# Will this change to a Trainium2 kernel pass its check?

The kernel runs 3 model parts in a row (tinystar, lstm, stablelm) on the 8 cores of one Trainium2 chip. It is written with Tile and Bass and kept as a source tree under src/, which a build step joins into one file. The check builds it, runs it in the instruction-level simulator with the race detector on, and compares the outputs with a reference. The source before the change passes.

## The change

~~~diff
--- a/src/common/exchange.py
+++ b/src/common/exchange.py
@@ -2,18 +2,21 @@
 from concourse.libnrt import ArmIdentity, PhysicalAddress, logical_to_physical_core_id
 from concourse.replica_groups import get_dma_mask_from_physical
 from src.common.types import CORES, GROUP
-def route_to_first(arm):
-    rank = arm.logical % CORES
-    phys = logical_to_physical_core_id(arm.logical - rank, arm.node_id_4)
-    first = PhysicalAddress.from_phys(phys, arm.node_id_4)
-    return rank, first.pnc, first.rid, get_dma_mask_from_physical(arm.pa.phys, first.phys)
+def route(arm, to):
+    phys = logical_to_physical_core_id(arm.logical - arm.logical % CORES + to, arm.node_id_4)
+    target = PhysicalAddress.from_phys(phys, arm.node_id_4)
+    return target.pnc, target.rid, get_dma_mask_from_physical(arm.pa.phys, target.phys)
 def arriving_on_first():
     sums = {}
     for k in range(128):
-        rank, _, _, mask = route_to_first(arm := ArmIdentity(k, n=128))
-        sums.setdefault(arm.logical - rank, []).append(bin(mask).count("1"))
+        _, _, mask = route(arm := ArmIdentity(k, n=128), 0)
+        sums.setdefault(arm.logical - arm.logical % CORES, []).append(bin(mask).count("1"))
     (total,) = {sum(counts) for counts in sums.values()}
     return total
+def arriving_from_partner():
+    arms = [ArmIdentity(k, n=128) for k in range(128)]
+    (count,) = {bin(route(arm, arm.logical % CORES ^ 1)[2]).count("1") for arm in arms}
+    return count
 class Exchange:
     def __init__(self, core, outs=(), firsts=(), stream=None):
         self.core, self.outs, self.firsts, self.left = core, list(outs), list(firsts), len(outs) + len(firsts)
@@ -38,16 +41,34 @@
     def send_to_first(self, parts):
         cc = self.collective
         for arm in self.core.tc.SwitchCoreId([mybir.EngineType.Pool], n=128):
-            rank, pid, routing_id, mask = route_to_first(arm)
-            route = dict(pid=pid, routing_id=routing_id, dma_engine_mask=mask)
+            rank = arm.logical % CORES
+            pid, routing_id, mask = route(arm, 0)
             for n, mine in parts.items():
                 recv, local = cc.sems[2 * (len(self.outs) + n) : 2 * (len(self.outs) + n) + 2]
-                cc.remote_dma(self.firsts[n][1](rank), mine, remote_sem=recv, local_sem=local, **route)
+                at = dict(pid=pid, routing_id=routing_id, dma_engine_mask=mask)
+                cc.remote_dma(self.firsts[n][1](rank), mine, remote_sem=recv, local_sem=local, **at)
                 cc.wait_inc(local, bin(mask).count("1"), acquire_for_writing=[mine])
                 if rank == 0:
                     cc.wait_inc(recv, arriving_on_first(), acquire=[self.firsts[n][0]])
         for _ in parts:
             self._sent()
+class PairExchange:
+    def __init__(self, core, outs):
+        self.core, self.outs, self.left = core, list(outs), len(outs)
+        self.manager = core.tc.collective(replica_groups=GROUP, shared_outs=self.outs, sems=2 * self.left, stream="first", alternate_barrier_sems=True)
+        self.collective = self.manager.__enter__()
+    def send(self, mine, part):
+        cc = self.collective
+        recv, local = cc.sems[2 * part : 2 * part + 2]
+        for arm in self.core.tc.SwitchCoreId([mybir.EngineType.Pool], n=128):
+            pid, routing_id, mask = route(arm, arm.logical % CORES ^ 1)
+            cc.remote_dma(self.outs[part], mine, remote_sem=recv, local_sem=local, pid=pid, routing_id=routing_id, dma_engine_mask=mask)
+        sent = cc.wait_inc(local, arriving_from_partner(), acquire_for_writing=[mine])
+        arrived = cc.wait_inc(recv, arriving_from_partner(), acquire=[self.outs[part]])
+        self.left -= 1
+        if not self.left:
+            self.manager.__exit__(None, None, None)
+        return sent, arrived
 def store_on_first(core, engine, out, source):
     engine.dma_start(out=out, in_=source, cond=core.pid < 1)
 
--- a/src/common/plan.py
+++ b/src/common/plan.py
@@ -24,8 +24,9 @@
     *lstm.FIXED,
     *stablelm.FIXED,
 ])
-KEYS = lay(RING, [("ring", SLOT * SLOTS)])
+KEYS = lay(RING, [("ring", SLOT * (SLOTS + 1))])
 WORK = lay(KEYS, [("keys", 65536)])
+lay(RING + SLOT * SLOTS, tinystar.IN_RING, KEYS)
 lay(WORK, tinystar.WORK)
 lay(WORK, lstm.WORK + stablelm.WORK)
 GAP = RING + stablelm.GAP
--- a/src/common/ring.py
+++ b/src/common/ring.py
@@ -1,3 +1,3 @@
 SLOT = 9216
-SLOTS = 8
+SLOTS = 7
 
--- a/src/late.py
+++ b/src/late.py
@@ -1,7 +1,7 @@
 from src.stablelm.layer import Attention
 from src.tinystar import handover
 LATE = """
-    d0 r0 d1 k2  r1 p0 d2 k1  s r2 d3 k1 b1 b1  r3 b3 b1 b1 k2 b1 o d4 p2 r4 k4 d5 p3 r5 k4 b1  b1 p4 b1 b1
+    d0 r0 d1 k2  r1 p0 d2 k1  s r2 d3 k1 b1 b1  r3 b3 b1 b1 k2 b1 o d4 p2 r4 k4 d5 p3 r5 k3 b1  b1 p4 b1 b1
     b1 d6 m6 y b2 p5  d7 r7 p6 v c b1 p7
 """
 def late_layers(core, lstm, keys, angles, y0, outs):
--- a/src/loads.py
+++ b/src/loads.py
@@ -12,13 +12,16 @@
     kv1, q1, o1, up1, down1 = tinystar.loads(ins, 1)
     return [
         kv0, q0,
-        Gate("kv0"), o0, *up0, *down0[:2], kv1, *down0[2:], q1, *keys[:2],
-        Gate("kv1+"), o1, *up1, *down1, w_in, w_back, keys[2],
-        Gate("xt"), lstm_o, *keys[3:5], sq,
+        Gate("kv0"), o0, *up0, *down0,
+        Gate("h0"), kv1, q1, o1,
+        Gate("sums0"), up1[0],
+        Gate("kv1"), up1[1], *down1, w_in, w_back, keys[0],
+        Gate("h1"), *keys[1:4],
+        Gate("xt"), lstm_o, *keys[4:6], sq,
         Gate("state0"), sk,
-        Gate("state1"), keys[5],
-        Gate("state2"), sv, *keys[6:8],
-        Gate("state3"), *keys[8:12],
+        Gate("state1"), keys[6],
+        Gate("state2"), sv, *keys[7:9],
+        Gate("state3"), *keys[9:12],
         Gate("state4"), *keys[12:], *values[0:2],
         Gate("state5"), so, *values[2:],
     ]
--- a/src/main.py
+++ b/src/main.py
@@ -3,6 +3,9 @@
 def input_shard_spec():
     columns = (None, ALL)
     return {
+        "tinystar_w_up": (None, None, "hbm"),
+        "tinystar_b_up": (None, "hbm"),
+        "tinystar_w_down": (None, "hbm", None),
         "lstm_w_o": columns,
         "lstm_b_o": (ALL,),
         "stablelm_w_q": columns,
--- a/src/schedule.py
+++ b/src/schedule.py
@@ -41,6 +41,8 @@
                 first.append(lstm_weights.turn_gate_biases(core, "up"))
             elif norm == "a1":
                 core.stable_gains.turn("total")
+            elif norm == "m1":
+                keys.turn_groups(1, "SS")
         x, lstm_input = tinystar.run(core, x, load_rest, idle)
         y0 = handover.round_output(core, x)
         lstm_input.send_first(y0)
--- a/src/tinystar/config.py
+++ b/src/tinystar/config.py
@@ -4,7 +4,7 @@
 KT = WIDTH // 128
 HEADS, HEAD = 12, 64
 PAIRS = HEADS // 2
-HIDDEN = 3072
+HIDDEN = 3072 // 2
 EPS = 1e-5
 SCALE = 0.125
 PHASES, PHASE_TOKENS = 4, 32
--- a/src/tinystar/ffn.py
+++ b/src/tinystar/ffn.py
@@ -1,52 +1,52 @@
+from src.common.exchange import PairExchange
 from src.common.matmul import accumulate
-from src.common.pipe import pipe
 from src.common.types import ACT, ALU, BF16, F32, P
 from src.tinystar.config import HIDDEN, KT, TOKENS, WIDTH
 from src.tinystar.output import HALVES
+from src.tinystar.weights import CHUNKS
 BLOCKS = HIDDEN // P
 PER_BANK = 3
-BANKS = 4
-def up(core, body, i, h, weights, hid, banks, group):
-    nc, bank = core.nc, banks[group % BANKS]
-    body.wait("tensor", "scalar", PER_BANK * (group + 1 - BANKS))
-    for n in range(PER_BANK):
-        j = PER_BANK * group + n
-        columns = weights[j // KT][:].rearrange("p k (q j) -> p k j q", j=KT)[:, :, j % KT, :]
-        last = accumulate(nc, bank[:, n, :], [(columns[:, k, :], h[:, k, :]) for k in range(KT)])
-    body.wait("scalar", "tensor", body.step("tensor", last))
-    for n in range(PER_BANK):
-        j = PER_BANK * group + n
-        bias = core.gains.at("b_up", HIDDEN // WIDTH * i + j // KT, j % KT)
-        body.step("scalar", nc.scalar.activation(hid[:, j, :], bank[:, n, :], ACT.Gelu_apprx_tanh, bias=bias))
-def down(core, body, i, weights, hid, bank, x, lo, hi, first):
+def open_exchange(core, i):
+    h = core.arena.tile("h_in", [P, KT, TOKENS], BF16, name=f"h_in{i}")
+    sums = core.arena.tile("partial_in", [P, WIDTH], F32, name=f"partial_in{i}")
+    return PairExchange(core, [h[:], sums[:]]), h, sums
+def up(core, i, h, weights, hid, role):
     nc = core.nc
-    for k in range(BLOCKS):
-        if first and k % PER_BANK == 0:
-            body.wait("tensor", "scalar", k + PER_BANK)
-        last = nc.tensor.matmul(bank[:], hid[:, k, :], weights[k // KT][:, k % KT, lo:hi], start=k == 0, stop=False)
-        if not first and k % KT == KT - 1:
-            body.step("tensor", last)
-            body.finished("tensor", weights[k // KT])
-    ones, bias = core.consts.ones[0:1, 0:TOKENS], core.rows.at("b_down", WIDTH * i + lo, hi - lo)
-    last = nc.tensor.matmul(bank[:], ones, bias, start=False, stop=True)
-    body.wait("vector", "tensor", body.step("tensor", last))
-    body.step("vector", nc.vector.tensor_tensor(x[:, lo:hi], x[:, lo:hi], bank[:], ALU.add))
-def feed_forward(core, i, x, h):
-    arena = core.arena
-    hid = arena.tile("hid", [P, BLOCKS, TOKENS], BF16, name=f"hid{i}")
-    ups = [core.stream.get(f"up{i}{j}", ahead=0) for j in range(HIDDEN // WIDTH)]
-    downs = [core.stream.get(f"down{i}{j}", ahead=0) for j in range(HIDDEN // WIDTH)]
-    banks = [arena.bank("up", [P, PER_BANK, TOKENS], F32, turn=n, name=f"up{i}_bank{n}") for n in range(BANKS)]
-    sums = [arena.bank("queries", [P, WIDTH // 2], F32, turn=n, name=f"down{i}_bank{n}") for n in range(2)]
-    with pipe(core, f"ffn{i}") as body:
-        for group in range(BLOCKS // PER_BANK):
-            up(core, body, i, h, ups, hid, banks, group)
-            if group % 2:
-                body.finished("tensor", ups[group // 2])
-        for n, (lo, hi) in enumerate(HALVES):
-            down(core, body, i, downs, hid, sums[n], x, lo, hi, n == 0)
-        body.finished("tensor", h, hid, core.consts.ones, core.rows.tile)
-        body.finished("scalar", core.gains.tile, *banks)
-        body.finished("vector", x, *sums)
+    for group in range(BLOCKS // PER_BANK):
+        bank = core.arena.bank(role, [P, PER_BANK, TOKENS], F32, turn=group, name=f"{role}{i}_bank{group}")
+        blocks = range(PER_BANK * group, PER_BANK * (group + 1))
+        for j in blocks:
+            columns = weights[j // KT][:].rearrange("p k (q j) -> p k j q", j=KT)[:, :, j % KT, :]
+            accumulate(nc, bank[:, j % PER_BANK, :], [(columns[:, k, :], h[:, k, :]) for k in range(KT)])
+        for j in blocks:
+            bias = core.gains.at("b_up", CHUNKS * i + j // KT, j % KT)
+            nc.scalar.activation(hid[:, j, :], bank[:, j % PER_BANK, :], ACT.Gelu_apprx_tanh, bias=bias)
+def down(core, i, weights, hid, role, half, bias=False):
+    lo, hi = HALVES[half]
+    bank = core.arena.bank(role, [P, WIDTH // 2], F32, turn=half, name=f"{role}{i}_bank{half}")
+    pairs = [(hid[:, k, :], weights[k // KT][:, k % KT, lo:hi]) for k in range(BLOCKS)]
+    if bias:
+        pairs.insert(0, (core.consts.ones[0:1, 0:TOKENS], core.rows.at("b_down", WIDTH * i + lo, hi - lo)))
+    accumulate(core.nc, bank[:], pairs)
+    return bank
+def feed_forward(core, i, x, h, exchange, h_in, sums_in):
+    arena, nc = core.arena, core.nc
+    core.stream.open(f"h{i}", exchange.send(h[:], 0))
+    own, other = (arena.tile("hid", [P, BLOCKS, TOKENS], BF16, at=3072 * n, name=f"hid{i}{n}") for n in range(2))
+    ups = [core.stream.get(f"up{i}{j}", ahead=0) for j in range(CHUNKS)]
+    downs = [core.stream.get(f"down{i}{j}", ahead=0) for j in range(CHUNKS)]
     core.stream.run_ahead(4)
+    up(core, i, h, ups, own, "up")
+    up(core, i, h_in, ups, other, "up_in")
+    partial = arena.tile("partial", [P, WIDTH], F32, name=f"partial{i}")
+    for half, copy in enumerate((nc.vector.tensor_copy, nc.scalar.copy)):
+        lo, hi = HALVES[half]
+        copy(partial[:, lo:hi], down(core, i, downs, other, "down_in", half)[:])
+    core.stream.open(f"sums{i}", exchange.send(partial[:], 1))
+    banks = [down(core, i, downs, own, "down", half, bias=True) for half in range(2)]
+    core.stream.run_ahead(4)
+    for half, (lo, hi) in enumerate(HALVES):
+        nc.vector.tensor_tensor(x[:, lo:hi], x[:, lo:hi], banks[half][:], ALU.add)
+        if half == 0:
+            nc.vector.tensor_tensor(x[:], x[:], sums_in[:], ALU.add)
 
--- a/src/tinystar/layer.py
+++ b/src/tinystar/layer.py
@@ -5,7 +5,7 @@
 from src.tinystar.config import HEAD, HEADS, LAYERS, TOKENS, WIDTH
 from src.tinystar.handover import Input
 from src.tinystar.project import keys_and_values, normed, queries
-from src.tinystar.ffn import feed_forward
+from src.tinystar.ffn import feed_forward, open_exchange
 from src.tinystar.output import attention_output
 def load_tokens(core, ins):
     raw = core.arena.tile("x_first", [P, WIDTH], BF16, name="x_first")
@@ -35,21 +35,22 @@
             core.nc.scalar.copy(x[:], raw[:])
             qt, kt = padded(core)
         keys_and_values(core, i, h, every, exchange)
+        exchange, h_in, sums_in = open_exchange(core, i)
         core.warm(3, "turn_keys")
         queries(core, i, h, qt)
         attention = Attention(core, i, qt, kt)
         if i == 0:
             core.consts.cast("step", "spread", "split")
-            core.stream.start("up01")
+            core.stream.start("up00")
             load_rest()
         attention.take(every)
         mix = attention.run()
         attention_output(core, i, x, mix)
+        idle(f"m{i}")
+        h = normed(core, x, i, "g_m", "b_m", f"m{i}")
+        feed_forward(core, i, x, h, exchange, h_in, sums_in)
         if i == LAYERS - 1:
             lstm_input = Input(core)
-        idle(f"m{i}")
-        h = normed(core, x, i, "g_m", "b_m", f"m{i}")
-        feed_forward(core, i, x, h)
         idle(f"a{i + 1}")
     return x, lstm_input
 
--- a/src/tinystar/plan.py
+++ b/src/tinystar/plan.py
@@ -13,6 +13,7 @@
     ("rows", 9728),
     ("wkv", 1536),
 ]
+IN_RING = [("h_in", 1536), ("partial", 3072), ("partial_in", 3072)]
 SHARED = {"const_raw": "hid", "kv": "mixed", "x_first": "mix", "gains_rows": "x", "y0t": "hid"}
 BANKS = {
     "wide": (0, 2, 2),
@@ -21,5 +22,8 @@
     "narrow": (4, 1, 3),
     "total": (7, 1, 1),
     "up": (4, 1, 4),
+    "up_in": (0, 1, 4),
+    "down_in": (4, 1, 2),
+    "down": (6, 1, 2),
 }
 
~~~

## Review

The change sets SLOTS to 7, adds PairExchange and splits the feed-forward between two cores. The first question is which files exist in src and where the touched modules sit.

~~~text
$ wc -l src/*
    1 src/NAME
  206 src/build.py
   24 src/common/arena.py
   47 src/common/consts.py
   24 src/common/core.py
   52 src/common/exchange.py
    7 src/common/matmul.py
   14 src/common/norm.py
    4 src/common/order.py
   21 src/common/pipe.py
   36 src/common/plan.py
    2 src/common/ring.py
   57 src/common/stream.py
   21 src/common/transpose.py
    9 src/common/types.py
   33 src/common/vectors.py
   41 src/late.py
   24 src/loads.py
    5 src/lstm/config.py
   53 src/lstm/layer.py
   37 src/lstm/output.py
   10 src/lstm/plan.py
   26 src/lstm/state.py
   47 src/lstm/step.py
   34 src/lstm/weights.py
   19 src/main.py
   51 src/schedule.py
   30 src/stablelm/cache.py
   12 src/stablelm/config.py
   59 src/stablelm/layer.py
   44 src/stablelm/mix.py
   20 src/stablelm/output.py
   38 src/stablelm/plan.py
   69 src/stablelm/project.py
   38 src/stablelm/scores.py
   52 src/stablelm/softmax.py
   23 src/stablelm/weights.py
  113 src/tinystar/attend.py
   14 src/tinystar/config.py
   51 src/tinystar/ffn.py
   46 src/tinystar/handover.py
   54 src/tinystar/layer.py
   12 src/tinystar/output.py
   24 src/tinystar/plan.py
   45 src/tinystar/project.py
   26 src/tinystar/weights.py
 1675 total
~~~

The listing answered the file question: the memory layout is likely in src/common/plan.py (36 lines) and the loading order in src/common/stream.py (57 lines). This read asks where each region starts, and what the new IN_RING line lays against.

~~~text
$ cat -n src/common/plan.py | sed -n '1,36p'
1	from src.common.ring import SLOT, SLOTS
2	from src.lstm import plan as lstm
3	from src.stablelm import plan as stablelm
4	from src.tinystar import plan as tinystar
5	SBUF_BYTES = 192 * 1024
6	BANK_BYTES = 2048
7	SPOTS = {}
8	BANKS = tinystar.BANKS | lstm.BANKS | stablelm.BANKS
9	def lay(first, table, limit=SBUF_BYTES):
10	    for name, size in table:
11	        assert name not in SPOTS and first % 32 == 0, name
12	        SPOTS[name] = (first, size)
13	        first += size
14	    assert first <= limit, f"{table[-1][0]} ends at {first}, {first - limit} bytes too far"
15	    return first
16	RING = lay(0, [
17	    ("fixed", 32),
18	    ("consts", 2688),
19	    ("gains", 384),
20	    ("stable_gains", 128),
21	    ("angles", 32),
22	    ("rows_late", 2560),
23	    ("small", 1024),
24	    *lstm.FIXED,
25	    *stablelm.FIXED,
26	])
27	KEYS = lay(RING, [("ring", SLOT * SLOTS)])
28	WORK = lay(KEYS, [("keys", 65536)])
29	lay(WORK, tinystar.WORK)
30	lay(WORK, lstm.WORK + stablelm.WORK)
31	GAP = RING + stablelm.GAP
32	lay(GAP, stablelm.EARLY, GAP + stablelm.GAP_BYTES)
33	lay(GAP, stablelm.LATE, GAP + stablelm.GAP_BYTES)
34	for table in (tinystar.SHARED, stablelm.SHARED):
35	    for spot, owner in table.items():
36	        SPOTS[spot] = SPOTS[owner]
~~~

The stream decides which load may start when and into which ring slot. This read asks how gates, start, open, get and run_ahead work and what they count.

~~~text
$ cat -n src/common/stream.py | sed -n '1,57p'
1	from src.common.order import wait_for
2	from src.common.ring import SLOT, SLOTS
3	from src.common.types import BF16
4	SEMAPHORES = 12
5	IN_FLIGHT = 4
6	RUN = 4608
7	class Load:
8	    def __init__(self, name, shape, parts, spot=None, at=0, run=RUN):
9	        self.name, self.shape, self.parts, self.spot, self.at, self.run = name, shape, parts, spot, at, run
10	class Gate:
11	    def __init__(self, name):
12	        self.name = name
13	class Stream:
14	    def __init__(self, core, items):
15	        self.core, self.items, self.next, self.slot, self.count = core, list(items), 0, 0, 0
16	        self.landed = [core.tc.alloc_semaphore(f"landed{i}") for i in range(SEMAPHORES)]
17	        self.tiles, self.marks, self.gate, self.sections = {}, {}, None, []
18	    def open(self, name, marks):
19	        self.marks[name], self.marks[name + "+"] = marks
20	    def start(self, name):
21	        while name not in self.tiles:
22	            self._step()
23	    def run_ahead(self, count):
24	        for _ in range(count):
25	            if self.next == len(self.items) or (isinstance(self.items[self.next], Gate) and self.items[self.next].name not in self.marks):
26	                return
27	            self._step()
28	    def get(self, name, ahead=4):
29	        self.start(name)
30	        self.run_ahead(ahead)
31	        return self.tiles[name]
32	    def _step(self):
33	        item, core = self.items[self.next], self.core
34	        self.next += 1
35	        if isinstance(item, Gate):
36	            self.gate = self.marks[item.name]
37	            return
38	        if item.spot is None:
39	            spot, at = "ring", self.slot % SLOTS * SLOT
40	            self.slot += 1
41	        else:
42	            spot, at = item.spot, item.at
43	        tile = core.arena.tile(spot, item.shape, BF16, at=at, name=f"w_{item.name}")
44	        landed = self.landed[self.count % SEMAPHORES]
45	        self.count += 1
46	        done = {(landed, 16 * len(item.parts)): [tile[:]]}
47	        with core.tc.tile_critical(name=f"load_{item.name}", done=done) as section:
48	            for pick, source in item.parts:
49	                core.nc.sync.dma_start(out=pick(tile), in_=source, max_dma_last_dim=item.run).then_inc(landed, 16)
50	        if self.gate is not None:
51	            wait_for(core.tc, section, self.gate.ins.name, "bulk loads wait for the exchange")
52	        self.sections.append(section)
53	        if len(self.sections) > IN_FLIGHT:
54	            wait_for(core.tc, section, self.sections[-1 - IN_FLIGHT].name, "an exchange queues behind loads in flight")
55	        self.tiles[item.name] = tile
56	def whole(tile):
57	    return tile[:]
~~~

plan.py line 27 keeps 8 slots of bytes under ring after the change, and line 31 places stablelm's GAP at an offset inside ring; stream.py lines 39 and 50 to 54 give slot rotation, gates and a four-load window. This read asks what stablelm lays at GAP and whether it assumes SLOTS.

~~~text
$ cat -n src/stablelm/plan.py | sed -n '1,38p'
1	FIXED = [("stable_gains_rows", 2048)]
2	WORK = [
3	    ("y0", 1536),
4	    ("values", 8192),
5	    ("sx", 2048),
6	    ("query_blocks", 2048),
7	    ("v_new", 512),
8	    ("scores", 2048),
9	    ("top", 256),
10	    ("spread_max", 512),
11	]
12	SHARED = {"weight_sums": "smix_all", "y2_mine": "v_new", "smix": "spread_max"}
13	WEIGHTS = {"sk": 0, "sv": 8192, "so": 55296, "sq": 63488}
14	GAP, GAP_BYTES = 16384, 20480
15	EARLY = [
16	    ("sxn", 2048),
17	    ("sh", 4096),
18	    ("qk", 1024),
19	    ("turning", 1024),
20	    ("product", 1024),
21	    ("angles_cast", 64),
22	]
23	LATE = [
24	    ("shifted", 2048),
25	    ("weight_blocks", 4096),
26	    ("new_diagonal", 1024),
27	    ("srec", 2048),
28	    ("smix_half", 2048),
29	    ("smix_all", 4096),
30	    ("y2", 4096),
31	]
32	BANKS = {"late": (5, 1, 2), "qk": (7, 1, 1), "odd": (4, 1, 1)}
33	def values_spot(group):
34	    if group < 2:
35	        return "values", 4096 * group
36	    if group < 4:
37	        return "ring", WEIGHTS["sq"] + 4096 * (group - 2)
38	    return ("ring", 4096 * (group - 4)) if group < 8 else ("keys", 4096 * (group - 8))
~~~

stablelm/plan.py answered: GAP is ring offset 16384 with 20480 bytes, and WEIGHTS puts sq at ring offset 63488, so it can reach the bytes from 64512 (7 times 9216) where h_in, partial and partial_in now lie. The change also moves keys in the load list behind gates h0, sums0 and h1. The order in schedule.py decides which tiles are turned at m1. This read asks what idle does at each norm and what follows the tiny layers.

~~~text
$ cat -n src/schedule.py | sed -n '1,51p'
1	from contextlib import ExitStack
2	from src.common.core import Core
3	from src.common.types import ACT
4	from src.common.stream import Stream
5	from src.common.vectors import Columns, Rows
6	from src.loads import bulk
7	from src.late import late_layers
8	from src.lstm.layer import Lstm
9	from src.lstm import state as lstm_state
10	from src.lstm import weights as lstm_weights
11	from src.stablelm import weights as stablelm_weights
12	from src.stablelm.cache import Keys
13	from src.tinystar import handover
14	from src.tinystar import layer as tinystar
15	from src.tinystar import weights as tinystar_weights
16	def run(tc, ins, outs):
17	    with ExitStack() as stack:
18	        core = Core(stack, tc)
19	        stack.enter_context(tc.manual_schedule())
20	        x = tinystar.load_tokens(core, ins)
21	        core.stream = Stream(core, bulk(core, ins))
22	        core.stream.start("q0")
23	        core.load_consts()
24	        core.consts.load("eye")
25	        core.gains = Columns(core, "gains", 6, tinystar_weights.column_vectors(ins), core.nc.scalar)
26	        core.consts.cast("eye")
27	        core.rows = Rows(core, "rows", tinystar_weights.row_vectors(ins), core.nc.scalar)
28	        core.consts.load("step", "spread", "split")
29	        late, first = [], []
30	        def load_rest():
31	            core.stable_gains = Columns(core, "stable_gains", 8, stablelm_weights.column_vectors(ins), core.nc.gpsimd)
32	            rows = lstm_weights.row_vectors(ins, core.pid) + stablelm_weights.row_vectors(ins)
33	            core.rows_late = Rows(core, "rows_late", rows, core.nc.gpsimd)
34	            late.extend([
35	                lstm_state.load_state(core, ins), lstm_weights.load_output_bias(core, ins), stablelm_weights.load_angles(core, ins)
36	            ])
37	        keys = Keys(core, "turn_keys")
38	        def idle(norm):
39	            if norm == "m0":
40	                first.extend(lstm_state.turn_state(core, *late[0], keys.role, "narrow"))
41	                first.append(lstm_weights.turn_gate_biases(core, "up"))
42	            elif norm == "a1":
43	                core.stable_gains.turn("total")
44	        x, lstm_input = tinystar.run(core, x, load_rest, idle)
45	        y0 = handover.round_output(core, x)
46	        lstm_input.send_first(y0)
47	        keys.role = "late"
48	        core.nc.scalar.preload_act_table(ACT.Exp)
49	        keys.turn_groups(2)
50	        core.warm(6, "rows")
51	        late_layers(core, Lstm(core, *first, late[1], lstm_input), keys, late[2], y0, outs)
~~~

schedule.py lines 46 to 51 give send_first, then the keys, then the late layers; line 19 fixes program order per engine. This read asks which tiny loads take ring slots and how the column vectors follow CHUNKS.

~~~text
$ cat -n src/tinystar/weights.py | sed -n '1,26p'
1	from src.common.stream import Load, whole
2	from src.common.types import P
3	from src.tinystar.config import HEAD, HIDDEN, KT, WIDTH
4	CHUNKS = HIDDEN // WIDTH
5	def spread(ap):
6	    return ap.rearrange("(p k) n -> p k n", p=P)
7	def loads(ins, i):
8	    w = {k: ins[f"tinystar_w_{k}"][i] for k in ("q", "k", "v", "o", "up", "down")}
9	    kv = Load(f"kv{i}", [P, KT, 2 * HEAD], [
10	        (lambda t: t[:, :, 0:HEAD], spread(w["k"])),
11	        (lambda t: t[:, :, HEAD : 2 * HEAD], spread(w["v"])),
12	    ], spot="wkv")
13	    q = Load(f"q{i}", [P, KT, WIDTH], [(whole, spread(w["q"]))])
14	    o = Load(f"o{i}", [P, KT, WIDTH], [(whole, w["o"].rearrange("(k p) n -> p k n", p=P))])
15	    ups, downs = [], []
16	    for j in range(CHUNKS):
17	        cut = slice(j * WIDTH, (j + 1) * WIDTH)
18	        ups.append(Load(f"up{i}{j}", [P, KT, WIDTH], [(whole, spread(w["up"][:, cut]))]))
19	        downs.append(Load(f"down{i}{j}", [P, KT, WIDTH], [(whole, spread(w["down"][cut, :]))]))
20	    return kv, q, o, ups, downs
21	def column_vectors(ins):
22	    up = ins["tinystar_b_up"][:, :].rearrange("l (u n) -> (l u) n", u=CHUNKS)
23	    return [(k, ins[f"tinystar_{k}"][:, :]) for k in ("g_a", "b_a", "g_m", "b_m")] + [("b_up", up)]
24	def row_vectors(ins):
25	    flat = lambda k: ins[f"tinystar_{k}"][:, :].rearrange("l n -> (l n)").unsqueeze(0)
26	    return [(k, flat(k)) for k in ("b_k", "b_v", "b_q", "b_o", "b_down")]
~~~

Loads in lstm and stablelm take fixed offsets rather than ring slots. This grep asks for every Load, stream call, turn_groups and slot constant across src.

~~~text
$ grep -rnE 'Load\(|stream\.|turn_groups|SLOT|WEIGHTS\[|values_spot|\"ring\"|values_load|key_load|Exchange' src
src/tinystar/handover.py:1:from src.common.exchange import Exchange, store_on_first
src/tinystar/handover.py:17:        self.exchange = Exchange(core, [self.out(0)])
src/tinystar/handover.py:29:        self.core.stream.open("xt", self.send(0, self.exchange, 0))
src/tinystar/handover.py:43:    Exchange(core, firsts=[(rows[:, :], lambda rank: slots[rank])]).send_to_first({0: y0[:]})
src/tinystar/output.py:6:    w, nc = core.stream.get(f"o{i}"), core.nc
src/tinystar/layer.py:3:from src.common.exchange import Exchange
src/tinystar/layer.py:31:        exchange = Exchange(core, [every[:]])
src/tinystar/layer.py:43:            core.stream.start("up01")
src/tinystar/project.py:21:    w = core.stream.get(f"kv{i}")
src/tinystar/project.py:29:    core.stream.open(f"kv{i}", exchange.send(mine[:], "R (j m) f -> S (R m) j f", sizes={"m": 16}))
src/tinystar/project.py:32:    w = core.stream.get(f"q{i}")
src/tinystar/weights.py:9:    kv = Load(f"kv{i}", [P, KT, 2 * HEAD], [
src/tinystar/weights.py:13:    q = Load(f"q{i}", [P, KT, WIDTH], [(whole, spread(w["q"]))])
src/tinystar/weights.py:14:    o = Load(f"o{i}", [P, KT, WIDTH], [(whole, w["o"].rearrange("(k p) n -> p k n", p=P))])
src/tinystar/weights.py:18:        ups.append(Load(f"up{i}{j}", [P, KT, WIDTH], [(whole, spread(w["up"][:, cut]))]))
src/tinystar/weights.py:19:        downs.append(Load(f"down{i}{j}", [P, KT, WIDTH], [(whole, spread(w["down"][cut, :]))]))
src/tinystar/ffn.py:37:    ups = [core.stream.get(f"up{i}{j}", ahead=0) for j in range(HIDDEN // WIDTH)]
src/tinystar/ffn.py:38:    downs = [core.stream.get(f"down{i}{j}", ahead=0) for j in range(HIDDEN // WIDTH)]
src/tinystar/ffn.py:51:    core.stream.run_ahead(4)
src/schedule.py:22:        core.stream.start("q0")
src/schedule.py:49:        keys.turn_groups(2)
src/common/stream.py:2:from src.common.ring import SLOT, SLOTS
src/common/stream.py:39:            spot, at = "ring", self.slot % SLOTS * SLOT
src/common/plan.py:1:from src.common.ring import SLOT, SLOTS
src/common/plan.py:27:KEYS = lay(RING, [("ring", SLOT * SLOTS)])
src/common/ring.py:1:SLOT = 9216
src/common/ring.py:2:SLOTS = 8
src/common/exchange.py:17:class Exchange:
src/lstm/step.py:1:from src.common.exchange import Exchange
src/lstm/step.py:42:            self.exchange = Exchange(core, [self.tile[:], *more], firsts, "state")
src/lstm/step.py:46:        self.core.stream.open(f"state{self.t}", self.exchange.send(mine[:], "R p f -> S p R f", part=self.part))
src/lstm/output.py:2:from src.common.exchange import Exchange
src/lstm/output.py:25:    exchange = Exchange(core, [rows[:].rearrange("s r t u -> s r (t u)")], stream="rows")
src/lstm/output.py:28:    core.stream.open("rows", exchange.send(flat, "R (c j) f -> S (j c) R f", sizes={"c": 8}))
src/lstm/layer.py:12:        self.w_in, self.w_back, self.w_o = stream.get("w_in"), stream.get("w_back"), stream.get("lstm_o")
src/lstm/layer.py:25:            self.core.stream.open(f"state{t}", self.input.send(ahead, following.exchange, 1))
src/lstm/layer.py:37:            self.core.stream.run_ahead(20)
src/lstm/weights.py:12:        Load("w_in", [P, KT, 4, P], gate_blocks(ins["lstm_w_in"], pid), "ring", WEIGHTS["w_in"]),
src/lstm/weights.py:13:        Load("w_back", [P, KT, 4, P], gate_blocks(ins["lstm_w_back"], pid), "ring", WEIGHTS["w_back"]),
src/lstm/weights.py:14:        Load("lstm_o", [P, KT, P], [(whole, ins["lstm_w_o"][:, :].rearrange("(k p) n -> p k n", p=P))], "ring", WEIGHTS["lstm_o"]),
(56 lines in all)
~~~

keys0 is turned earlier now through turn_groups with the argument SS in schedule.py at m1, by the diff. This read asks what Keys does with its stream, banks and engines.

~~~text
$ cat -n src/stablelm/cache.py | sed -n '1,30p'
1	from src.common.stream import Load
2	from src.common.types import BF16, P
3	from src.stablelm.config import GROUP_SEQS
4	from src.stablelm.plan import values_spot
5	def group(cache, g):
6	    view = cache[:, :, :, :].rearrange("b h (sh sl) e -> (h sh) b (sl e)", sl=4)
7	    return view[:, g * GROUP_SEQS : (g + 1) * GROUP_SEQS, :]
8	def flat(tile):
9	    return tile[:].rearrange("p b a n -> p b (a n)")
10	def key_load(ins, g):
11	    return Load(f"keys{g}", [P, GROUP_SEQS, 2, P], [(flat, group(ins["stablelm_k_past"], g))], "keys", 4096 * g)
12	def value_load(ins, g):
13	    return Load(f"values{g}", [P, GROUP_SEQS, 2, P], [(flat, group(ins["stablelm_v_past"], g))], *values_spot(g))
14	class Keys:
15	    def __init__(self, core, role):
16	        self.core, self.tiles, self.role = core, [], role
17	    def turn(self, engines="VS"):
18	        core, nc, g = self.core, self.core.nc, len(self.tiles)
19	        tile = core.stream.get(f"keys{g}", ahead=1)
20	        self.tiles.append(tile)
21	        for half in range(2):
22	            bank = core.arena.bank(self.role, [P, 4, 2, P], BF16, turn=half, name=f"keys_bank{g}{half}")
23	            for b in range(4):
24	                for a in range(2):
25	                    nc.tensor.transpose(bank[:, b, a, :], tile[:, 4 * half + b, a, :], core.consts.eye[:])
26	            copy = nc.vector.tensor_copy if engines[half] == "V" else nc.scalar.copy
27	            copy(tile[:, 4 * half : 4 * half + 4, :, :], bank[:])
28	    def turn_groups(self, n, engines="VS"):
29	        for _ in range(n):
30	            self.turn(engines)
~~~

cache.py lines 17 to 19 fetch keys0 for the turn at m1; w_in and w_back take fixed ring offsets. This grep asks for the lstm plan's offsets and spots.

~~~text
$ grep -rnE . src/lstm/plan.py
1:FIXED = [("state", 3072), ("cell", 768), ("state_mine", 384), ("h0", 2048), ("c0", 256), ("lstm_b_o", 256), ("gate_bias", 32)]
2:WORK = [
3:    ("xt", 9216),
4:    ("x_mine", 1536),
5:    ("step", 3456),
6:    ("y1_mine", 2048),
7:    ("y1", 4096),
8:]
9:WEIGHTS = {"w_in": 36864, "w_back": 45056, "lstm_o": 53248}
10:BANKS = {"gates": (0, 1, 3), "rows": (3, 1, 1)}
~~~

New slot order: q0, o0, up00, up01, down00, down01, q1 take 0 to 6, then o1 0, up10 1, up11 2, down10 3, down11 4. Slot 4 starts at 36864, the offset of w_in in lstm/plan.py line 9. If a newer tile overlaps an older one that is still to be read, the pool must refuse, wait or let the bytes go. The docs may state the rule for tiles of a pool at explicit offsets, when an older tile is read after a newer one took its bytes. This grep asks which pages speak of it.

~~~text
$ grep -rnE 'offset=|overlap|released|deadlock|stale' docs
(library or docs, not printed)
~~~

docs/trainium-docs/programming-models/02-tile.md line 29 refers to a section on tile offsets. This grep asks at which lines that page sets out the rules for offsets and release.

~~~text
$ grep -rnE 'Tile offsets|offset|release|cycle' docs/trainium-docs/programming-models/02-tile.md
(library or docs, not printed)
~~~

02-tile.md line 48 says a first write waits until earlier tiles on the bytes have had their last use, and line 246 that a release depends on every accessor; so w_in waits for down11's last matmul. This grep asks whether manual_schedule keeps each queue in traced order.

~~~text
$ grep -rnE manual_schedule docs/trainium-docs/programming-models/02-tile.md
(library or docs, not printed)
~~~

02-tile.md line 184 says each engine issues in the written order under manual_schedule and Tile still adds every wait. Slots, offsets and orders read so far give a cycle through down11, w_in, keys0 and the turn at m1. The question is what the check reports on the changed kernel.

## Verdict

1. The change sets SLOTS to 7 and CHUNKS to 2, reorders the loads, and turns keys0 at m1 before the layer 1 feed-forward.
2. Before, keys0 and keys1 stood ahead of w_in (loads.py 15 and 16, in the diff) and were turned after the feed-forward (schedule.py 49).
3. stream.py 39 with the new list puts q0, o0, up00, up01, down00, down01, q1 in slots 0 to 6, then o1 0, up10 1, up11 2, down10 3, down11 4. Slot 4 is 36864 to 46080. lstm/plan.py 9 puts w_in at 36864 and w_back at 45056, so both overlap down11.
4. 02-tile.md 48 and 246: the first write of w_in waits for the last use of down11, the matmuls of feed_forward(1).
5. The new list is down11, w_in, w_back, keys0. All go to nc.sync (stream.py 49), in written order (schedule.py 19, 02-tile.md 184), so keys0 stays behind w_in.
6. cache.py 25 transposes keys0 on the tensor engine at m1, written before those matmuls, so they stay behind it. This closes a cycle and weighs most: deadlock.
7. Open, weighed lower: tail bytes from 64512 against sq (stablelm/plan.py 13; offset waits by 02-tile.md 48).

Forecast: deadlock.

## The check

~~~text
tile_stack_tinystar_lstm_stablelm.py: 44 modules, 1549 lines
E   concourse.bass_interp.DeadlockException: Deadlock detected!
E   Tile w_w_in_1674 (needed by I-5583, InstRemoteWaitInc from src/common/stream.py:47) is waiting for a slot of tag 'offset=52576 bytes=8192 bufs=1 align_bytes=32' of pool 'arena' (bufs=1); live tiles on the bytes of that tag's free slots: w_down11_1331.
E   If tiles on the same bytes must be live at the same time, give one of them other bytes, for example with offset= or a larger ring window.
Core 0 deadlocked waiting for tile slot w_w_in_1674 (space=SB, bytes=1048576, tag=Some("offset=52576 bytes=8192 bufs=1 align_bytes=32_arena_95")) in I-5583
(cores stuck: [0]; every core's waits and its program are in check.log)
1 failed
~~~

## Finding the cause

The output names w_w_in waiting for bytes where w_down11 is live, as traced. I-5583 is an InstRemoteWaitInc, so it matters which queue it stands in. This grep asks which instructions wait for I-5583.

~~~text
$ grep -rnE 'I-5583|waiting for|stuck|w_keys0|w_down11' check.log
3:Core 0, ins I-5584, InstNoOp from src/common/stream.py:47 deadlocked waiting for instruction I-5583, InstRemoteWaitInc from src/common/stream.py:47 to start in instruction I-5584
4:Core 0, ins I-1676, BassTileCriticalSection from src/common/stream.py:47 deadlocked waiting for instruction I-5583, InstRemoteWaitInc from src/common/stream.py:47 to start in instruction I-1676
5:Core 0, ins I-1676, BassTileCriticalSection from src/common/stream.py:47 deadlocked waiting for instruction I-5584, InstNoOp from src/common/stream.py:47 to start in instruction I-1676
6:Core 0, ins I-1681, InstRemoteWaitInc from src/common/stream.py:47 deadlocked waiting for instruction I-5583, InstRemoteWaitInc from src/common/stream.py:47 to complete in instruction I-1681
7:Core 0, ins I-1681, InstRemoteWaitInc from src/common/stream.py:47 deadlocked waiting for instruction I-1676, BassTileCriticalSection from src/common/stream.py:47 to start in instruction I-1681
8:Core 0, ins I-5585, InstNoOp from src/common/stream.py:47 deadlocked waiting for instruction I-1681, InstRemoteWaitInc from src/common/stream.py:47 to start in instruction I-5585
9:Core 0, ins I-5585, InstNoOp from src/common/stream.py:47 deadlocked waiting for instruction I-1676, BassTileCriticalSection from src/common/stream.py:47 to start in instruction I-5585
10:Core 0, ins I-5586, InstRemoteWaitInc from src/common/stream.py:47 deadlocked waiting for instruction I-1681, InstRemoteWaitInc from src/common/stream.py:47 to complete in instruction I-5586
11:Core 0, ins I-5586, InstRemoteWaitInc from src/common/stream.py:47 deadlocked waiting for instruction I-5584, InstNoOp from src/common/stream.py:47 to start in instruction I-5586
12:Core 0, ins I-5586, InstRemoteWaitInc from src/common/stream.py:47 deadlocked waiting for instruction I-5585, InstNoOp from src/common/stream.py:47 to start in instruction I-5586
13:Core 0, ins I-5588, InstRemoteWaitInc from src/common/stream.py:47 deadlocked waiting for instruction I-5586, InstRemoteWaitInc from src/common/stream.py:47 to start in instruction I-5588
14:Core 0, ins I-5589, InstNoOp from src/common/stream.py:47 deadlocked waiting for instruction I-5586, InstRemoteWaitInc from src/common/stream.py:47 to start in instruction I-5589
15:Core 0, ins I-5589, InstNoOp from src/common/stream.py:47 deadlocked waiting for instruction I-5588, InstRemoteWaitInc from src/common/stream.py:47 to start in instruction I-5589
16:Core 0, ins I-5589, InstNoOp from src/common/stream.py:47 deadlocked waiting for instruction I-5585, InstNoOp from src/common/stream.py:47 to start in instruction I-5589
17:Core 0, ins I-1684, BassTileCriticalSection from src/common/stream.py:47 deadlocked waiting for instruction I-5588, InstRemoteWaitInc from src/common/stream.py:47 to start in instruction I-1684
18:Core 0, ins I-1684, BassTileCriticalSection from src/common/stream.py:47 deadlocked waiting for instruction I-5589, InstNoOp from src/common/stream.py:47 to start in instruction I-1684
[cut]
~~~

check.log lines 4 to 37 show section I-1676 waiting on I-5583, then a chain to I-1694, which the transposes from I-1721 wait for. They do not show an engine. This grep asks which engine the program lines give for these.

~~~text
$ grep -rnE '^[^d]*(I-1676|I-1681|I-5583|I-5586)\b[^d]*(engine|SP|Pool|Sync)|(SP|Pool|Sync|engine).*(I-1681|I-5583)\b' check.log
10656:Core 0, ins I-5512, BassTilePoolBoundary (release boundary of pool arena) from src/schedule.py:17 deadlocked waiting for instruction I-1681, InstRemoteWaitInc from src/common/stream.py:47 to complete in instruction I-5512
10836:Core 0, ins I-5512, BassTilePoolBoundary (release boundary of pool arena) from src/schedule.py:17 deadlocked waiting for instruction I-5583, InstRemoteWaitInc from src/common/stream.py:47 to complete in instruction I-5512
~~~

The two printed lines name no engine for I-5583. It comes from a load's section, and stream.py line 49 issues the loads on nc.sync, so it most likely stands on SP. The cycle then needs keys0 behind w_in. The question is whether loading keys0 before w_in lets the check go through.

The message names w_w_in waiting for bytes on which w_down11 is live. The new list and 7 slots place down11 in slot 4, ring bytes 36864 to 46080, and w_in lies at 36864 (lstm/plan.py line 9), so its SP wait I-5583 needs the last down11 matmul of feed_forward for layer 1. keys0 follows w_in and w_back in the list, and check.log lines 3 to 37 show the chain from I-5583 to the keys0 marker I-1694, for which the transposes from I-1721 (cache.py line 25) wait. The new turn_groups(1, "SS") at m1 puts those transposes on the tensor engine before the down11 matmuls, which closes the cycle. The list line with w_in and w_back ahead of keys[0] set it off together with that turn.

~~~diff
--- a/src/loads.py
+++ b/src/loads.py
@@ -15,7 +15,7 @@
         Gate("kv0"), o0, *up0, *down0,
         Gate("h0"), kv1, q1, o1,
         Gate("sums0"), up1[0],
-        Gate("kv1"), up1[1], *down1, w_in, w_back, keys[0],
+        Gate("kv1"), up1[1], *down1, keys[0], w_in, w_back,
         Gate("h1"), *keys[1:4],
         Gate("xt"), lstm_o, *keys[4:6], sq,
         Gate("state0"), sk,
~~~

The build should no longer find the cycle: keys0 should land without waiting for down11, its turn at m1 should run, the layer 1 feed-forward should follow, and w_in should then take the freed bytes. The check likely passes, with the run and the compared values still unseen.

~~~text
tile_stack_tinystar_lstm_stablelm.py: 44 modules, 1549 lines
Relative error of output 0 in the simulator: 4.515e-03
Relative error of output 1 in the simulator: 4.834e-03
Relative error of output 2 in the simulator: 5.906e-03
1 passed
~~~

## Why

In the changed src/loads.py, keys0 follows w_in and w_back, all loaded on nc.sync in written order. With seven slots, down11 takes ring slot 4, bytes 36864 to 46080, and w_in starts at 36864. At the build, w_w_in waits for bytes on which w_down11 is live, and down11 is last used by matmuls of the layer 1 feed-forward. The new turn at m1 in src/schedule.py puts the transposes of keys0 ahead of those matmuls on the tensor engine, closing the cycle. Moving only keys[0] ahead of w_in passed, which bears this out; the runs tried neither eight slots nor a later turn.

Loading keys0 behind w_in, while its transposes preceded the last use of the bytes w_in needed, deadlocked; with keys0 loaded ahead of w_in, as in the source before, the check passed.

Read before the verdict: src/common/plan.py:1-36, src/common/stream.py:1-57, src/stablelm/plan.py:1-38, src/schedule.py:1-51, src/tinystar/weights.py:1-26, src/stablelm/cache.py:1-30.
